# Will this change to a Trainium2 kernel pass its check?

The kernel runs 3 model parts in a row (tinystar, lstm, stablelm) on the 8 cores of one Trainium2 chip. It is written with Tile and Bass and kept as a source tree under src/, which a build step joins into one file. The check builds it, runs it in the instruction-level simulator with the race detector on, and compares the outputs with a reference. The source before the change passes.

## The change

~~~diff
--- a/src/duet.py
+++ b/src/duet.py
@@ -11,8 +11,12 @@
         self.own, self.vectors, self.ins = lanes.dma(), vectors, ins
     def turn(self, n):
         return lambda s: self.keys.turn(s, n)
-    def pump(self, n):
-        return lambda s: self.stream.pump(s, n)
+    def pump(self, n, behind=False):
+        def piece(s):
+            if behind:
+                s.sp.wait(s.dve, s.dve.n)
+            self.stream.pump(s, n)
+        return piece
     def drive(self, i, quarters, step=(0, 1)):
         return lambda s: cell.drive(s, self.arena, self.c, self.ls, i, quarters, step)
     def second_drive(self, s):
@@ -26,12 +30,16 @@
         return piece
     def own_inputs(self, s):
         project.own_columns(s, self.c, self.ls, s.dve)
-    def product(self, i):
-        return lambda s: project.product(s, self.arena, self.c, self.ls, i, 7)
-    def turned_rows(self, i):
-        return lambda s: project.turned(s, self.arena, self.c, self.ls, i, 7)
-    def first_rows(self, s):
-        project.first_rows(s, self.arena, self.c, self.ls, 6)
+    def own_rows(self, *steps):
+        def piece(s):
+            for n in steps:
+                project.rows(s, self.arena, self.c, self.ls, n, 7, s.act)
+        return piece
+    def first_rows(self, n):
+        def piece(s):
+            project.rows(s, self.arena, self.c, self.ls, n, 7, s.dve)
+            project.first_rows(s, self.arena, self.ls, n, 6)
+        return piece
     def statistics(self, s):
         heads.statistics(s, self.sl)
     def own_columns(self, s):
@@ -64,14 +72,14 @@
         low, high = (0, 1), (2, 3)
         return (
             (self.second_drive, self.pump(3), self.drive(1, low), self.turn(6)),
-            (self.drive(1, high), self.own_inputs, self.columns, self.pump(2), self.drive(2, low), self.turn(2), self.decode.prepare),
-            (self.product(0), self.drive(2, (2,)), self.first_rows, self.pump(2), self.drive(2, (3,)), self.turned_rows(0), self.turn(4)),
+            (self.drive(1, high), self.own_inputs, self.columns, self.pump(2), self.first_rows(0), self.drive(2, low), self.turn(2), self.decode.prepare),
+            (self.first_rows(1), self.pump(2, behind=True), self.drive(2, high), self.turn(4)),
             (self.statistics, self.drive(3, low + high)),
             (self.own_columns, self.pump(2), self.qkv(0), self.qkv(1), self.rotate),
-            (self.pump(4), self.queries, self.product(1), self.scores(0), self.turned_rows(1), self.rows(0)),
-            (self.pump(4), self.product(2), self.scores(1), self.scores(2), self.rows(1), self.weigh(0), self.weigh(1), self.rows(2), self.spread(0), self.spread(1)),
+            (self.pump(4), self.queries, self.own_rows(2, 3), self.scores(0), self.rows(0)),
+            (self.pump(4), self.own_rows(4, 5), self.scores(1), self.scores(2), self.rows(1), self.weigh(0), self.weigh(1), self.rows(2), self.spread(0), self.spread(1)),
             (self.scores(3), self.rows(3), self.weigh(2), self.weigh(3), self.qkv(2), self.mixed(0), self.mixed(1), self.spread(2),
-             self.taken(0), self.finished(0), self.spread(3), self.mixed(2), self.mixed(3)),
+             self.taken(0), self.finished(0), self.spread(3), self.own_rows(6), self.mixed(2), self.mixed(3)),
         )
     def sends(self):
         ls, sl, out = self.ls, self.sl, self.outputs
@@ -97,13 +105,10 @@
         with Section(lanes, "mix") as s:
             self.taken(1)(s)
             self.finished(1)(s)
-            self.turned_rows(2)(s)
-            self.product(3)(s)
+            self.own_rows(7)(s)
         for half in range(2):
             self.exchange.gather(sl.mixall[half][:].rearrange("p r u b -> p r (u b)"), sl.mixt[half][:].rearrange("p u b -> p (u b)"))
         output.run(lanes, arena, sl, 0)
-        with Section(lanes, "rows") as s:
-            self.turned_rows(3)(s)
         output.run(lanes, arena, sl, 1)
         rows = [outputs.rows(ls, i) for i in (2, 3)]
         last = [(sl.y2all[half][part], sl.y2[half][part], lambda r, half=half, part=part: sl.y2all[half][part, r, :], range(8))
--- a/src/lstm/load.py
+++ b/src/lstm/load.py
@@ -9,11 +9,12 @@
     return view[:, bass.ds(pid, 1)]
 def loads(ins, c, p):
     bias = ins["lstm_b_in"].rearrange("(o g c u) -> o g c u", o=1, g=4, c=8)
-    b_in = Load(p.b_in, *((p.b_in[0:1, q * P:(q + 1) * P], bias[:, q, bass.ds(c.pid, 1), :].rearrange("o c u -> o (c u)")) for q in range(4)))
+    b_row = own(c.pid, ins["lstm_b_o"].rearrange("(o c n) -> o c n", o=1, c=8)).rearrange("o c n -> o (c n)")
+    b_in = Load(p.b_in, *((p.b_in[0:1, q * P:(q + 1) * P], bias[:, q, bass.ds(c.pid, 1), :].rearrange("o c u -> o (c u)")) for q in range(4)),
+                (p.b_in[0:1, 4 * P:], b_row))
     c0 = own(c.pid, ins["lstm_c0"].rearrange("b (c u) -> b c u", c=8)).rearrange("b c u -> b (c u)")
-    b_row = own(c.pid, ins["lstm_b_o"].rearrange("(o c n) -> o c n", o=1, c=8)).rearrange("o c n -> o (c n)")
     w_own = own(c.pid, ins["lstm_w_o"].rearrange("(k p) (c u) -> p c k u", p=P, c=8)).rearrange("p c k u -> p (c k) u")
     h0 = [Load(t, (t[:], ins["lstm_h0"][:, i * HID // 2:(i + 1) * HID // 2])) for i, t in enumerate(p.h0)]
     return [gate_columns(c.pid, p.w_back, ins["lstm_w_back"]), gate_columns(c.pid, p.w_in, ins["lstm_w_in"]), *h0, Load(p.c0, (p.c0[:], c0)),
-            Load(p.b_row, (p.b_row[:], b_row)), b_in, Load(p.w_own, (p.w_own[:], w_own))]
+            b_in, Load(p.w_own, (p.w_own[:], w_own))]
 
--- a/src/lstm/plan.py
+++ b/src/lstm/plan.py
@@ -18,13 +18,12 @@
         self.gate = act.take("ls_gate", [P, 4, SEQS], F32)
         self.prod = act.take("ls_prod", [P, 2, SEQS], F32)
         self.xsend = act.take("ls_xsend", [P, STEPS, FT, PER], BF16)
-        self.yt = act.take("ls_yt", [P, 2, SEQS], BF16)
         self.y1 = [act.take(f"ls_y1{i}", [SEQS, 2, P], BF16) for i in range(4)]
         self.y0 = arena.region("act", skip=46080).take("y0", [P, FT * P], BF16)
         const = arena.region("const", skip=11 * 1024)
         self.w_own = const.take("ls_w_own", [P, KT, P], BF16)
-        self.b_in = const.take("ls_b_in", [P, 4 * P], BF16)
-        self.b_own = const.take("ls_b_own", [P, 1], F32)
+        self.b_in = const.take("ls_b_in", [P, 5 * P], BF16)
+        self.natural = const.take("ls_natural", [SEQS, SEQS], BF16)
         raw = arena.region("raw")
         self.w_in = raw.take("ls_w_in", [P, KT, 4 * P], BF16)
         self.w_back = raw.take("ls_w_back", [P, KT, 4 * P], BF16)
@@ -32,6 +31,5 @@
         self.h0 = [keys.take(f"ls_h0{i}", [SEQS, HID // 2], BF16) for i in range(2)]
         late = arena.region("ring", skip=62 * 1024)
         self.c0 = late.take("ls_c0", [SEQS, P], BF16)
-        self.b_row = late.take("ls_b_row", [1, P], BF16)
         self.first = late.take("ls_first", [P, P], BF16)
 
--- a/src/lstm/project.py
+++ b/src/lstm/project.py
@@ -1,44 +1,39 @@
 import concourse.bass as bass
 from src.common import moves
-from src.common.types import P, Act
+from src.common.types import P
 from src.lstm.config import AHEAD, FT, KT, PER, SEQS
+FIRST = (slice(0, SEQS), slice(SEQS, P))
 def own_columns(s, c, p, lane):
+    copy = s.lanes.nc.scalar.copy if lane is s.act else s.lanes.nc.vector.tensor_copy
     for i, n in enumerate(AHEAD):
         src = p.xt[i][:].rearrange("p r (n f b) -> p n f r b", f=FT, b=PER)[:, :, bass.ds(c.pid % FT, 1)]
         out = p.xown[:, i:i + n, :].rearrange("p n (f r b) -> p n f r b", f=1, r=8)
-        lane.mark((s.lanes.nc.scalar.copy if lane is s.act else s.lanes.nc.vector.tensor_copy)(out, src))
-    s.done(lane, p.xown, *p.xt)
-def product(s, arena, c, p, i, bank):
-    nc = s.lanes.nc
-    ps = arena.bank(bank)[:, 0:2 * SEQS]
-    s.claim(s.pe, bank)
+        lane.mark(copy(out, src))
+    lane.mark(copy(p.natural[:].rearrange("p (b r) -> p r b", r=8), c.ident[0:SEQS, 0:SEQS].rearrange("p (r b) -> p r b", r=8)))
+    s.give(p.xown.name, lane)
+    s.done(lane, p.xown, p.natural, c.ident, *p.xt)
+def rows(s, arena, c, p, n, bank, lane):
+    nc, i, t = s.lanes.nc, *divmod(n, 2)
+    ps = arena.bank(bank)[0:SEQS, 0:P]
+    s.claim(s.pe, bank, p.xown.name)
     for k in range(KT):
-        nc.tensor.matmul(ps, lhsT=p.w_own[:, k, :], rhs=p.state[i][:, :, k, :], start=k == 0, stop=False)
-    last = nc.tensor.matmul(ps, lhsT=c.ident[:], rhs=p.xown[:, 2 * i:2 * i + 2, :], start=False, stop=True)
-    s.act.wait(s.pe, s.pe.mark(last))
-    s.claim(s.act, "yt read")
-    for t in range(2):
-        out, src = p.yt[:, t, :].rearrange("p (b r) -> p r b", r=8), ps[:, t * SEQS:(t + 1) * SEQS].rearrange("p (r b) -> p r b", r=8)
-        last = nc.scalar.activation(out, src, Act.Identity, bias=p.b_own[:, 0:1])
-    n = s.act.mark(last)
-    s.give(bank, s.act)
-    s.give("yt", s.act, n)
-    s.done(s.pe, p.w_own, p.state[i], p.xown, c.ident, arena.pairs[bank // 2])
-    s.done(s.act, p.yt, p.b_own, arena.pairs[bank // 2])
-def turned(s, arena, c, p, i, bank):
-    ps = arena.bank16(bank)[0:SEQS, 0:2 * P]
-    s.claim(s.pe, bank, "yt")
-    n = moves.turn(s, c, ps, [p.yt[:, t, :] for t in range(2)])
-    s.give("yt read", s.pe, n)
-    s.give(bank, s.act, moves.copy_after(s, s.act, p.y1[i][:].rearrange("p t u -> p (t u)"), ps, (s.pe, n)))
-    s.done(s.pe, p.yt, c.ident, arena.pairs[bank // 2])
-    s.hand(s.act, p.y1[i])
-    s.done(s.act, arena.pairs[bank // 2])
-def first_rows(s, arena, c, p, bank):
-    ps = arena.bank16(bank)[:, 0:P]
-    s.claim(s.pe, bank, "yt")
-    n = moves.turn(s, c, ps, [p.yt[:].rearrange("p t b -> p (t b)")[:, 0:P]])
-    s.give(bank, s.dve, moves.copy_after(s, s.dve, p.first[:], ps, (s.pe, n)))
-    s.done(s.pe, p.yt)
+        nc.tensor.matmul(ps, lhsT=p.state[i][:, t, k, :], rhs=p.w_own[:, k, :], start=k == 0, stop=False)
+    nc.tensor.matmul(ps, lhsT=p.xown[:, n, :], rhs=c.ident[:], start=False, stop=False)
+    k = s.pe.mark(nc.tensor.matmul(ps, lhsT=c.ones[:, 0:SEQS], rhs=p.b_in[:, 4 * P:], start=False, stop=True))
+    s.done(s.pe, p.w_own, p.state[i], p.xown, p.b_in, c.ident, c.ones, arena.pairs[bank // 2])
+    k = moves.copy_after(s, lane, p.y1[i][:, t, :], ps, (s.pe, k))
+    s.give(bank, lane, k)
+    s.give(("rows", n), lane, k)
+    s.hand(lane, p.y1[i])
+    s.done(lane, arena.pairs[bank // 2])
+def first_rows(s, arena, p, n, bank):
+    nc, part = s.lanes.nc, FIRST[n]
+    ps = arena.bank(bank)[part, 0:P]
+    s.claim(s.pe, bank, ("rows", n))
+    n = s.pe.mark(nc.tensor.matmul(ps, lhsT=p.natural[:, 0:part.stop - part.start], rhs=p.y1[0][:, n, :], start=True, stop=True))
+    s.give(bank, s.dve, moves.copy_after(s, s.dve, p.first[part, :], ps, (s.pe, n)))
+    s.hand(s.pe, p.y1[0])
+    s.done(s.pe, p.natural, arena.pairs[bank // 2])
     s.hand(s.dve, p.first)
+    s.done(s.dve, arena.pairs[bank // 2])
 
--- a/src/lstm/start.py
+++ b/src/lstm/start.py
@@ -29,12 +29,10 @@
     moves.copy_after(s, s.dve, by_core(p.h0t[:]), natural(ps[:, 0:KT * SEQS]), (s.pe, n))
     s.hand(s.dve, p.h0t)
     ps = arena.bank16(5)
-    nc.tensor.transpose(ps[:, 0:SEQS], p.c0[:], c.ident[0:SEQS, 0:SEQS])
-    n = s.pe.mark(nc.tensor.transpose(ps[:, SEQS:SEQS + 1], p.b_row[:], c.ident[0:1, 0:1]))
+    n = s.pe.mark(nc.tensor.transpose(ps[:, 0:SEQS], p.c0[:], c.ident[0:SEQS, 0:SEQS]))
     moves.copy_after(s, s.act, by_core(p.cell[0][:].unsqueeze(1)), natural(ps[:, 0:SEQS]), (s.pe, n))
-    moves.copy(s, s.act, p.b_own[:], ps[:, SEQS:SEQS + 1])
     cell.fold(s, p)
-    s.done(s.pe, *p.h0, p.c0, p.b_row, c.ident, arena.pairs[2])
+    s.done(s.pe, *p.h0, p.c0, c.ident, arena.pairs[2])
     s.done(s.dve, arena.pairs[2])
-    s.done(s.act, p.cell[0], p.b_own, arena.pairs[2])
+    s.done(s.act, p.cell[0], arena.pairs[2])
 
--- a/src/outputs.py
+++ b/src/outputs.py
@@ -5,21 +5,21 @@
     def __init__(self, nc, outs, pid):
         self.nc, self.outs, self.pid = nc, outs, pid
         self.y0 = nc.dram_tensor("y0all", [P, 8, D], BF16)
-        self.y1 = [nc.dram_tensor(f"y1all{i}", [SEQS, 8, 2 * P], BF16) for i in range(STEPS // 2)]
+        self.y1 = [nc.dram_tensor(f"y1all{i}", [SEQS, 2, 8 * P], BF16) for i in range(STEPS // 2)]
     def buffers(self):
         return [self.y0[:, :, :], *(t[:, :, :] for t in self.y1)]
     def tokens(self, ls, *cores):
         return self.y0[:, cores[0]:cores[-1] + 1, :], ls.y0[:], lambda r: self.y0[:, r, :], cores
     def rows(self, ls, i):
-        return self.y1[i][:, :, :], ls.y1[i][:].rearrange("b t u -> b (t u)"), lambda r: self.y1[i][:, r, :], range(8)
+        return self.y1[i][:, :, :], ls.y1[i][:], lambda r: self.y1[i][:, :, r * P:(r + 1) * P], range(8)
     def store_tokens(self):
         self.nc.sync.dma_start(out=self.outs[0].rearrange("(i c) d -> i c d", c=8), in_=self.y0[:, :, :], max_dma_last_dim=512,
                                cond=self.pid < 1)
     def store_rows(self, i):
-        for k in range(2):
-            first = (2 * i + k) * SEQS
-            rows = self.outs[1][first:first + SEQS, :].rearrange("b (r u) -> b r u", u=P)
-            self.nc.sync.dma_start(out=rows, in_=self.y1[i][:, :, k * P:(k + 1) * P], cond=self.pid < 1)
+        for t in range(2):
+            first = (2 * i + t) * SEQS
+            rows = self.outs[1][first:first + SEQS, :].rearrange("(b r) n -> r b n", r=8)
+            self.nc.sync.dma_start(out=rows, in_=self.y1[i][:, t, :].rearrange("(r b) n -> r b n", r=8), cond=self.pid < 1)
     def store_last(self, y2, half):
         rows = slice(half * 64, half * 64 + 64)
         self.nc.sync.dma_start(out=self.outs[2][rows, :], in_=y2[rows].rearrange("b r n -> b (r n)"), cond=self.pid < 1)
--- a/src/schedule.py
+++ b/src/schedule.py
@@ -28,11 +28,11 @@
     for i, slot in ((0, 5), (2, 2), (4, 3), (6, 4)):
         for load in values[i:i + 2]:
             load.over(slots[slot])
-    w_back, w_in, h0a, h0b, c0, b_row, b_in, w_own = lstm_load.loads(ins, c, ls)
+    w_back, w_in, h0a, h0b, c0, b_in, w_own = lstm_load.loads(ins, c, ls)
     for slot, loads in ((0, w_q), (1, w_k), (6, (c0, *w_v))):
         for load in loads:
             load.over(slots[slot])
-    return [*first, *second[:3], w_back, w_in, h0a, h0b, b_in, w_own, *second[3:], c0, b_row, *values[:2], *keys[:12], *w_q, *keys[12:15], *w_v, *w_k,
+    return [*first, *second[:3], w_back, w_in, h0a, h0b, b_in, w_own, *second[3:], c0, *values[:2], *keys[:12], *w_q, *keys[12:15], *w_v, *w_k,
             keys[15], *values[2:12], *w_o, *values[12:]]
 def run(tc, ins, outs):
     nc = tc.nc
--- a/src/tinystar/layers.py
+++ b/src/tinystar/layers.py
@@ -3,7 +3,7 @@
 def run(lanes, arena, c, p, stream, exchange, ins, vectors, y, tail, keys):
     gap = start.run(lanes, arena, c, p, stream, ins, *vectors)
     for l in range(LAYERS):
-        project.run(lanes, arena, c, p, l, stream, ((5, 0), (2, 4))[l])
+        project.run(lanes, arena, c, p, l, stream, ((5, 0), (2, 3))[l])
         exchange.gather(p.kvall[l][:], p.kv[:])
         if l == 0:
             start.later(lanes, arena, c, p, gap)
~~~

## Review

The diff moves the projection of the LSTM rows to a new function rows in src/lstm/project.py and places its pieces in the steps table of src/duet.py. The table depends on how sections, sends and pieces run. Question: in src/duet.py, what order do the pieces and the sends of y1 have before the change?

~~~text
$ cat -n src/duet.py | sed -n '1,80p'
1	from src.common import norm
2	from src.common.order import Section
3	from src.common.types import Act
4	from src.common.warm import warm
5	from src.lstm import cell, project, start, steps
6	from src.stablelm import attend, heads, load, output
7	class Duet:
8	    def __init__(self, lanes, arena, c, ls, sl, keys, stream, exchange, ins, vectors):
9	        self.lanes, self.arena, self.c, self.ls, self.sl, self.stream, self.exchange = lanes, arena, c, ls, sl, stream, exchange
10	        self.keys, self.decode = keys, attend.Decode(lanes.nc, arena, c, sl)
11	        self.own, self.vectors, self.ins = lanes.dma(), vectors, ins
12	    def turn(self, n):
13	        return lambda s: self.keys.turn(s, n)
14	    def pump(self, n):
15	        return lambda s: self.stream.pump(s, n)
16	    def drive(self, i, quarters, step=(0, 1)):
17	        return lambda s: cell.drive(s, self.arena, self.c, self.ls, i, quarters, step)
18	    def second_drive(self, s):
19	        self.drive(0, range(4), (1,))(s)
20	    def columns(self, s):
21	        load.columns(s, self.arena, self.c, self.sl, 4)
22	    def warm(self, n):
23	        def piece(s):
24	            warm(s, self.arena, 5, self.c.ident[:], self.ls.w_back[:, 0, :], n)
25	            s.done(s.pe, self.c.ident)
26	        return piece
27	    def own_inputs(self, s):
28	        project.own_columns(s, self.c, self.ls, s.dve)
29	    def product(self, i):
30	        return lambda s: project.product(s, self.arena, self.c, self.ls, i, 7)
31	    def turned_rows(self, i):
32	        return lambda s: project.turned(s, self.arena, self.c, self.ls, i, 7)
33	    def first_rows(self, s):
34	        project.first_rows(s, self.arena, self.c, self.ls, 6)
35	    def statistics(self, s):
36	        heads.statistics(s, self.sl)
37	    def own_columns(self, s):
38	        load.own_input(s, self.c, self.sl, self.own)
39	    def qkv(self, part):
40	        return lambda s: heads.project(s, self.arena, self.c, self.sl, part)
41	    def rotate(self, s):
42	        heads.rotate(s, self.sl)
43	    def queries(self, s):
44	        heads.spread(s, self.arena, self.c, self.sl, self.decode)
45	    def scores(self, g):
46	        return lambda s: self.decode.scores(s, g)
47	    def rows(self, *groups):
48	        return lambda s: self.decode.rows(s, *groups)
49	    def weigh(self, g):
50	        return lambda s: self.decode.weigh(s, g)
51	    def spread(self, g):
52	        return lambda s: self.decode.spread(s, g)
53	    def mixed(self, g):
54	        return lambda s: self.decode.mix(s, g)
55	    def taken(self, half):
56	        def piece(s):
57	            self.decode.take(s, 2 * half)
58	            self.decode.take(s, 2 * half + 1)
59	            self.decode.new_weights(s, half)
60	        return piece
61	    def finished(self, half):
62	        return lambda s: self.decode.finish(s, half)
63	    def pieces(self):
64	        low, high = (0, 1), (2, 3)
65	        return (
66	            (self.second_drive, self.pump(3), self.drive(1, low), self.turn(6)),
67	            (self.drive(1, high), self.own_inputs, self.columns, self.pump(2), self.drive(2, low), self.turn(2), self.decode.prepare),
68	            (self.product(0), self.drive(2, (2,)), self.first_rows, self.pump(2), self.drive(2, (3,)), self.turned_rows(0), self.turn(4)),
69	            (self.statistics, self.drive(3, low + high)),
70	            (self.own_columns, self.pump(2), self.qkv(0), self.qkv(1), self.rotate),
71	            (self.pump(4), self.queries, self.product(1), self.scores(0), self.turned_rows(1), self.rows(0)),
72	            (self.pump(4), self.product(2), self.scores(1), self.scores(2), self.rows(1), self.weigh(0), self.weigh(1), self.rows(2), self.spread(0), self.spread(1)),
73	            (self.scores(3), self.rows(3), self.weigh(2), self.weigh(3), self.qkv(2), self.mixed(0), self.mixed(1), self.spread(2),
74	             self.taken(0), self.finished(0), self.spread(3), self.mixed(2), self.mixed(3)),
75	        )
76	    def sends(self):
77	        ls, sl, out = self.ls, self.sl, self.outputs
78	        first = lambda cores, *rows: [lambda: self.exchange.to_first(*(out.rows(ls, i) for i in rows), kept=[out.tokens(ls, *cores)])]
79	        steps = [first((0, 1)), first((2, 3)), [lambda: self.exchange.gather(sl.x[:], ls.first[:])], first((4,)), first((5,), 0), first((6,)),
80	                 first((7,), 1) + [lambda: out.store_rows(0)]]
~~~

Lines 65 to 74 of src/duet.py showed the eight piece tuples, and lines 76 to 80 showed that sl.x is gathered from ls.first in the third send list and row pair 0 in the fifth. The end of the class was not shown. The diff calls s.claim, s.give, s.done, s.hand with Section from src.common.order (line 2). Question: how do these methods order accesses, and does hand or done allow two writers?

~~~text
$ cat -n src/common/order.py | sed -n '1,80p'
1	class Lane:
2	    def __init__(self, engine, sem):
3	        self.engine, self.sem, self.n, self.seen = engine, sem, 0, {}
4	    def mark(self, inst, by=1):
5	        inst.then_inc(self.sem, by)
6	        self.n += by
7	        return self.n
8	    def wait(self, other, n):
9	        if n > self.seen.get(other, 0):
10	            self.engine.wait_ge(other.sem, n)
11	            self.seen[other] = n
12	    def wait_self(self):
13	        self.wait(self, self.n)
14	class Lanes:
15	    def __init__(self, tc, dmas):
16	        nc = tc.nc
17	        self.tc, self.nc = tc, nc
18	        self.spare = [tc.alloc_semaphore(f"dma{i}") for i in range(dmas)]
19	        self.pe = Lane(nc.tensor, tc.alloc_semaphore("lane_pe"))
20	        self.act = Lane(nc.scalar, tc.alloc_semaphore("lane_act"))
21	        self.dve = Lane(nc.vector, tc.alloc_semaphore("lane_dve"))
22	        self.pool = Lane(nc.gpsimd, tc.alloc_semaphore("lane_pool"))
23	        self.sp = Lane(nc.sync, None)
24	        self.dmas = []
25	    def dma(self):
26	        lane = Lane(None, self.spare.pop(0))
27	        self.dmas.append(lane)
28	        return lane
29	class Section:
30	    def __init__(self, lanes, name):
31	        self.lanes, self.name, self.keys, self.credits, self.arrivals = lanes, name, {}, {}, {}
32	        self.ends, self.hands, self.banks = {}, [], {}
33	        self.pe, self.act, self.dve, self.pool, self.sp = lanes.pe, lanes.act, lanes.dve, lanes.pool, lanes.sp
34	    def _all(self):
35	        return [self.pe, self.act, self.dve, self.pool, self.sp, *self.lanes.dmas]
36	    def __enter__(self):
37	        for lane in self._all():
38	            lane.n, lane.seen = 0, {}
39	        self.guard = self.lanes.tc.tile_critical(name=self.name, done=self.keys)
40	        self.guard.__enter__()
41	        return self
42	    def done(self, lane, *tensors):
43	        self.banks.update({(lane, t.name): (lane.n, t) for t in tensors if t.name.startswith("banks")})
44	        self.ends.setdefault(lane, {}).update((t.name, t) for t in tensors if not t.name.startswith("banks"))
45	    def hand(self, lane, *tensors, skip=0):
46	        self.hands.append((lane, lane.n + skip, tensors))
47	    def alone(self, c, lane, *tensors):
48	        self.hand(lane, *tensors)
49	        lane.mark(lane.engine.copy(c.spark[:], c.minus_half[:]) if lane is self.act else lane.engine.engine_nop())
50	    def early(self, lane, *tensors):
51	        lane.engine.clobber_nop([lane.engine.lower_ap(t[:]) for t in tensors])
52	    def give(self, what, lane, n=None):
53	        self.credits.setdefault(what, []).append((lane, lane.n if n is None else n))
54	    def claim(self, lane, *what):
55	        for one in what:
56	            for other, n in self.credits.pop(one, ()):
57	                lane.wait(other, n)
58	    def arrived(self, lane, tensor):
59	        for dma, n in self.arrivals.get(tensor.name, ()):
60	            lane.wait(dma, n)
61	    def load(self, lane, out, in_, *tensors, engine=None, run=None):
62	        cap = {"max_dma_last_dim": run} if run else {}
63	        n = lane.mark((engine or self.lanes.nc.sync).dma_start(out=out, in_=in_, **cap), 16)
64	        if tensors:
65	            self.done(lane, *tensors)
66	        return n
67	    def __exit__(self, *args):
68	        if args[0] is None:
69	            for (lane, _), (n, bank) in self.banks.items():
70	                self.keys.setdefault((lane.sem, n), []).append(bank[:])
71	            for lane, n, tensors in self.hands:
72	                self.keys.setdefault((lane.sem, min(n, lane.n)), []).extend(t[:] for t in tensors)
73	            for lane in self._all():
74	                if lane.n:
75	                    self.keys.setdefault((lane.sem, lane.n), []).extend(t[:] for t in self.ends.get(lane, {}).values())
76	        return self.guard.__exit__(*args)
~~~

The diff uses steps from src.lstm (src/duet.py line 5) to run these pieces. Question: in src/lstm/steps.py, where do the pieces and sends stand in each step relative to the state tiles and the banks?

~~~text
$ cat -n src/lstm/steps.py | sed -n '1,60p'
1	from src.common.order import Section
2	from src.common.warm import warm
3	from src.lstm import cell
4	def run(lanes, arena, c, p, n, exchange, pieces, after):
5	    i, t = divmod(n, 2)
6	    with Section(lanes, f"step{n}") as s:
7	        s.early(s.pe, arena.pairs[i % 2])
8	        s.early(s.act, p.gate, p.prod, arena.pairs[i % 2])
9	        s.early(s.dve, p.gate, p.prod, *p.cell, p.send[t])
10	        if n == 0:
11	            for q in cell.ORDER:
12	                cell.back(s, arena, p, 0, 0, q, p.h0t)
13	            warm(s, arena, 4, c.ident[:], p.w_back[:, 0, :], 8)
14	            s.done(s.pe, c.ident)
15	            def add(q):
16	                cell.drive(s, arena, c, p, 0, (q,), (0,))
17	                return s.pe.n
18	            state = p.h0t
19	        else:
20	            state = p.state[(n - 1) // 2]
21	            add = lambda q: s.pe.mark(cell.back(s, arena, p, i, t, q, state[:, (n - 1) % 2]))
22	        cell.advance(s, arena, p, i, t, add)
23	        s.give(p.w_back.name, s.pe)
24	        s.done(s.pe, p.w_back, arena.pairs[i % 2])
25	        s.hand(s.pe, state)
26	        s.sp.wait(s.dve, s.dve.n)
27	        for piece in pieces:
28	            piece(s)
29	    exchange.gather(p.state[i][:, t], p.send[t][:])
30	    for piece in after:
31	        piece()
~~~

src/common/order.py lines 52 to 57 showed that claim pops credits, lines 45 to 46 that hand fixes the count present then, and lines 69 to 75 that done tensors other than banks close at the last count of their lane; two writers are not excluded there. src/lstm/steps.py lines 26 to 29 showed SP waiting for DVE before the pieces and the state gather after the section. The hazards opened include these: w_own or b_in read in step 1 before its load; rows 1 to 127 of the wider b_in unwritten; natural, first and y1 at new offsets; SP blocked by the wait on DVE; the DRAM layout. Question: what does the LSTM plan place in each region?

~~~text
$ cat -n src/lstm/plan.py | sed -n '1,40p'
1	from src.common.types import BF16, F32, P
2	from src.lstm.config import AHEAD, FT, HID, KT, PER, SEQS, STEPS
3	class Plan:
4	    def inputs(self, n, k):
5	        src = self.xt[0] if n == 0 else self.xt[1]
6	        return src[:].rearrange("p r (n f b) -> p n f r b", f=FT, b=PER)[:, max(n - 1, 0), k]
7	    def __init__(self, arena):
8	        early = arena.region("act", skip=3072)
9	        self.xt = [early.take(f"ls_xt{i}", [P, 8, n * FT * PER], BF16) for i, n in enumerate(AHEAD)]
10	        act = arena.region("act", skip=12 * 1024)
11	        self.state = [act.take(f"ls_state{i}", [P, 2, KT, SEQS], BF16) for i in range(4)]
12	        h0t = act.at
13	        self.h0t = act.take("ls_h0t", [P, KT, SEQS], BF16)
14	        self.xown = arena.place("ls_xown", [P, STEPS, SEQS], BF16, h0t)
15	        act = arena.region("act", skip=36 * 1024)
16	        self.send = [act.take(f"ls_send{i}", [P, SEQS], BF16) for i in range(2)]
17	        self.cell = [act.take(f"ls_cell{i}", [P, SEQS], F32) for i in range(2)]
18	        self.gate = act.take("ls_gate", [P, 4, SEQS], F32)
19	        self.prod = act.take("ls_prod", [P, 2, SEQS], F32)
20	        self.xsend = act.take("ls_xsend", [P, STEPS, FT, PER], BF16)
21	        self.yt = act.take("ls_yt", [P, 2, SEQS], BF16)
22	        self.y1 = [act.take(f"ls_y1{i}", [SEQS, 2, P], BF16) for i in range(4)]
23	        self.y0 = arena.region("act", skip=46080).take("y0", [P, FT * P], BF16)
24	        const = arena.region("const", skip=11 * 1024)
25	        self.w_own = const.take("ls_w_own", [P, KT, P], BF16)
26	        self.b_in = const.take("ls_b_in", [P, 4 * P], BF16)
27	        self.b_own = const.take("ls_b_own", [P, 1], F32)
28	        raw = arena.region("raw")
29	        self.w_in = raw.take("ls_w_in", [P, KT, 4 * P], BF16)
30	        self.w_back = raw.take("ls_w_back", [P, KT, 4 * P], BF16)
31	        keys = arena.region("keys", skip=60 * 1024 + P)
32	        self.h0 = [keys.take(f"ls_h0{i}", [SEQS, HID // 2], BF16) for i in range(2)]
33	        late = arena.region("ring", skip=62 * 1024)
34	        self.c0 = late.take("ls_c0", [SEQS, P], BF16)
35	        self.b_row = late.take("ls_b_row", [1, P], BF16)
36	        self.first = late.take("ls_first", [P, P], BF16)
~~~

From the diff hunk in src/lstm/project.py, the bias matmul reads all partitions of b_in and of c.ones. Question: where are b_in and ones cleared or sized, which sizes are SEQS, HID, AHEAD, where are region, over and pump defined, and who else in src/tinystar takes bytes from the const, act and ring regions?

~~~text
$ grep -rnE 'b_in\b|\bones\b|^(SEQS|PER|HID|KT|STEPS|FT|AHEAD)|SEQS, |def (region|pump|over|take|copy_after|bank|bank16|to_first|gather)|region\("(const|act|ring)' src
src/duet.py:14:    def pump(self, n):
src/duet.py:55:    def taken(self, half):
src/outputs.py:2:from src.lstm.config import SEQS, STEPS
src/outputs.py:8:        self.y1 = [nc.dram_tensor(f"y1all{i}", [SEQS, 8, 2 * P], BF16) for i in range(STEPS // 2)]
src/outputs.py:21:            rows = self.outs[1][first:first + SEQS, :].rearrange("b (r u) -> b r u", u=P)
src/tinystar/config.py:3:KT = D // 128
src/tinystar/start.py:31:    gap = arena.region("act", skip=36 * 1024).take("gap", [P, 2 * P], F32)
src/tinystar/plan.py:6:        act = arena.region("act")
src/tinystar/plan.py:11:        act = arena.region("act", skip=12 * 1024)
src/tinystar/plan.py:35:        self.tokens = arena.region("act", skip=37 * 1024).take("ts_tokens", [P, D], BF16)
src/tinystar/plan.py:36:        const = arena.region("const", skip=2048)
src/tinystar/plan.py:38:        late = arena.region("act", skip=43904)
src/tinystar/plan.py:46:        ring = arena.region("ring")
src/tinystar/ffn.py:15:def bank(arena, h):
src/tinystar/ffn.py:22:    n = s.pe.mark(nc.tensor.matmul(out, lhsT=c.ones[:, 0:P], rhs=p.rows[l][:, row + part.start:row + part.stop], start=False, stop=stop))
src/tinystar/ffn.py:82:        s.done(s.pe, *x, p.mix, p.rows[l], c.ones, c.ident)
src/tinystar/ffn.py:104:        s.done(s.pe, p.ht, p.htx[l], *downs, p.hid, *p.x, p.rows[l], c.ones, c.ident, *pairs)
src/tinystar/ffn.py:122:        s.done(s.pe, p.hid, p.partx, *p.x, p.rows[l], c.ident, c.ones)
src/schedule.py:31:    w_back, w_in, h0a, h0b, c0, b_row, b_in, w_own = lstm_load.loads(ins, c, ls)
src/schedule.py:35:    return [*first, *second[:3], w_back, w_in, h0a, h0b, b_in, w_own, *second[3:], c0, b_row, *values[:2], *keys[:12], *w_q, *keys[12:15], *w_v, *w_k,
src/schedule.py:44:    c = Consts(lanes, arena, first, (*ts.rows, ls.b_in, sl.bias))
src/common/moves.py:12:def copy_after(s, lane, out, in_, *counts):
src/common/arena.py:15:    def take(self, name, shape, dtype):
src/common/arena.py:31:    def region(self, name, skip=0):
src/common/arena.py:34:    def bank(self, i, n=1):
src/common/arena.py:37:    def bank16(self, i, n=1):
src/common/stream.py:8:    def over(self, *tensors):
src/common/stream.py:26:    def take(self):
src/common/stream.py:36:    def pump(self, s, n=1):
src/common/consts.py:7:        region = arena.region("const")
src/common/consts.py:9:        self.ones = region.take("ones", [P, 2 * P], BF16)
src/common/consts.py:23:            s.dve.mark(nc.vector.memset(self.ones[:], 1.0))
src/common/consts.py:32:            s.done(s.dve, self.ident, self.ones, self.minus_half, ident32, *rows)
src/common/exchange.py:17:    def gather(self, every, mine, pattern="R p f -> S p R f", hold=False):
src/common/exchange.py:29:    def to_first(self, *sends, kept=(), settle=None):
src/lstm/config.py:1:STEPS, SEQS, HID = 8, 96, 1024
src/lstm/config.py:2:KT = HID // 128
src/lstm/config.py:3:FT = 6
src/lstm/config.py:6:AHEAD = (1, STEPS - 1)
src/lstm/start.py:32:    nc.tensor.transpose(ps[:, 0:SEQS], p.c0[:], c.ident[0:SEQS, 0:SEQS])
(74 lines in all)
~~~

src/lstm/plan.py lines 15 to 22 and src/lstm/config.py lines 1 to 3, with PER taken as 12, place y1 after send 2*192, cell 2*384, gate 1536, prod 768 and xsend 8*6*12*2 = 1152 bytes, so at 36864 + 4608 = 41472 of act instead of 41856. src/common/consts.py line 23 sets ones to 1.0 and src/schedule.py line 44 gives b_in to Consts. The capped grep did not show the StableLM plan. Question: which TinyStar tiles lie in the act and const regions, per src/tinystar/plan.py?

~~~text
$ cat -n src/tinystar/plan.py | sed -n '1,62p'
1	from src.common.stream import Slots
2	from src.common.types import BF16, F32, P
3	from src.tinystar.config import B_Q, D, E, G_M, GROUPS, JT, KT, LAYERS, UT, VECTORS
4	class Plan:
5	    def __init__(self, arena):
6	        act = arena.region("act")
7	        self.x = [act.take(f"ts_x{name}", [P, D], BF16) for name in ("h", "l")]
8	        self.kvall = [act.take("ts_kvall0", [P, 8, P], BF16)]
9	        wkv = [act.at]
10	        self.wkv = [act.take("ts_wkv0", [P, KT, P], BF16)]
11	        act = arena.region("act", skip=12 * 1024)
12	        self.kvall.append(act.take("ts_kvall1", [P, 8, P], BF16))
13	        wkv.append(act.at)
14	        self.wkv.append(act.take("ts_wkv1", [P, KT, P], BF16))
15	        self.xn = act.take("ts_xn", [P, D], BF16)
16	        self.ht = act.take("ts_ht", [P, KT, P], BF16)
17	        self.qt = act.take("ts_qt", [P, GROUPS, 512], BF16)
18	        self.kt = act.take("ts_kt", [P, JT, P], BF16)
19	        self.kv = act.take("ts_kv", [P, P], BF16)
20	        self.vrow = act.take("ts_vrow", [P, JT, P], BF16)
21	        self.vt = act.take("ts_vt", [P, JT, E + 2], BF16)
22	        self.st = act.take("ts_st", [P, 2, 6], F32)
23	        self.mv = act.take("ts_mv", [P, 2], F32)
24	        self.rstd = act.take("ts_rstd", [P, 1], F32)
25	        self.top = act.take("ts_top", [P, 12], BF16)
26	        pt = act.at
27	        self.pt = [act.take(f"ts_pt{i}", [P, 512], BF16) for i in range(4)]
28	        self.htx = [arena.place(f"ts_htx{l}", [P, KT, P], BF16, at) for l, at in enumerate(wkv)]
29	        self.part, self.partx = (arena.place(f"ts_{name}", [P, D], BF16, pt + at) for name, at in (("part", 0), ("partx", 2048)))
30	        self.inv = act.take("ts_inv", [P, 4], F32)
31	        self.quotient = act.take("ts_quotient", [P, 4, E], BF16)
32	        self.mix = act.take("ts_mix", [P, KT, P], BF16)
33	        self.x32 = act.take("ts_x32", [P, D], F32)
34	        self.hid = act.take("ts_hid", [P, 2, UT, P], BF16)
35	        self.tokens = arena.region("act", skip=37 * 1024).take("ts_tokens", [P, D], BF16)
36	        const = arena.region("const", skip=2048)
37	        self.mask = const.take("ts_mask", [P, 2 * P], BF16)
38	        late = arena.region("act", skip=43904)
39	        assert act.at <= late.at
40	        self.maskt = late.take("ts_maskt", [P, 2, P], BF16)
41	        self.rows = [const.take(f"ts_rows{l}", [P, 2 * D], BF16) for l in range(LAYERS)]
42	        self.vrows = [const.take(f"ts_vrows{l}", [VECTORS - B_Q, P], BF16) for l in range(LAYERS)]
43	        self.vec16 = [const.take(f"ts_vec16{l}", [P, G_M], BF16) for l in range(LAYERS)]
44	        self.other16 = [const.take(f"ts_other16{l}", [P, B_Q - G_M], BF16) for l in range(LAYERS)]
45	        self.vec = [const.take(f"ts_vec{l}", [P, VECTORS], F32) for l in range(LAYERS)]
46	        ring = arena.region("ring")
47	        self.slots = Slots([ring.take(f"ts_w{i}", [P, 6, D], BF16) for i in range(7)])
~~~

The diff moves tiles of the act, const and ring regions, and the previous grep was cut at 40 lines. Question: in src/stablelm, which places and regions are taken, with what skips and sizes?

~~~text
$ grep -rnE 'region\(|\.take\(f?"|\.place\(|^[A-Z_, ]+ = ' src/stablelm
src/stablelm/config.py:1:BATCH, D, HEADS, E, PAST = 128, 2048, 4, 64, 128
src/stablelm/config.py:2:HALF = D // 2
src/stablelm/config.py:3:KT = D // 128
src/stablelm/config.py:4:OWN = HEADS * E
src/stablelm/config.py:5:RUN = 4 * E
src/stablelm/config.py:6:GROUPS, PER = 4, 32
src/stablelm/config.py:7:CHUNK = 8
src/stablelm/config.py:8:PARTS = PER // CHUNK
src/stablelm/config.py:9:ROT = 8
src/stablelm/config.py:10:EPS = 1e-6
src/stablelm/config.py:11:SCALE = 0.125
src/stablelm/plan.py:3:KB = 1024
src/stablelm/plan.py:4:VALUES = (("ring", 45 * KB), ("ring", 18 * KB), ("ring", 27 * KB), ("ring", 36 * KB), ("raw", 0), ("ring", 0), ("keys", 0), ("keys", 8 * KB))
src/stablelm/plan.py:7:        const = arena.region("const", skip=14 * KB + 512)
src/stablelm/plan.py:8:        self.rows = const.take("sl_rows", [2 * KT, P], BF16)
src/stablelm/plan.py:9:        self.vec = const.take("sl_vec", [P, 2 * KT], F32)
src/stablelm/plan.py:10:        self.bias = const.take("sl_bias", [P, 3 * OWN], BF16)
src/stablelm/plan.py:11:        self.cs16 = const.take("sl_cs16", [P, 4, ROT], BF16)
src/stablelm/plan.py:12:        self.cs = const.take("sl_cs", [P, 4, ROT], F32)
src/stablelm/plan.py:13:        self.stack = const.take("sl_stack", [P, OWN // HEADS], BF16)
src/stablelm/plan.py:14:        self.place = const.take("sl_place", [P, PER], F32)
src/stablelm/plan.py:15:        self.quarter = const.take("sl_quarter", [P, GROUPS], F32)
src/stablelm/plan.py:16:        self.w = [arena.region("ring", skip=skip * KB).take(f"sl_w{n}", [P, KT, OWN], BF16) for n, skip in (("q", 0), ("k", 9), ("v", 54))]
src/stablelm/plan.py:17:        self.w_o = arena.region("ring", skip=9 * KB).take("sl_w_o", [P, KT, OWN], BF16)
src/stablelm/plan.py:18:        keys = arena.region("keys")
src/stablelm/plan.py:19:        self.keys = [keys.take(f"sl_k{i}", [P, CHUNK, P, 2], BF16) for i in range(BATCH // CHUNK)]
src/stablelm/plan.py:20:        keys = arena.region("keys", skip=P)
src/stablelm/plan.py:21:        self.raw = [keys.take(f"sl_raw{i}", [P, CHUNK, RUN], BF16) for i in range(BATCH // CHUNK)]
src/stablelm/plan.py:23:        self.values = [arena.region(name, skip=skip).take(f"sl_v{i}", [P, CHUNK, RUN], BF16) for i, (name, skip) in enumerate(places)]
src/stablelm/plan.py:24:        early = arena.region("act")
src/stablelm/plan.py:25:        self.x = early.take("sl_x", [P, 8, P], BF16)
src/stablelm/plan.py:26:        self.xown = early.take("sl_xown", [P, OWN], BF16)
src/stablelm/plan.py:27:        self.st = early.take("sl_st", [P, 2, 6], F32)
src/stablelm/plan.py:28:        self.mv = early.take("sl_mv", [P, 2], F32)
src/stablelm/plan.py:29:        self.rstd = early.take("sl_rstd", [P, 1], F32)
src/stablelm/plan.py:30:        self.stat = early.take("sl_stat", [P, 8, GROUPS], F32)
src/stablelm/plan.py:31:        self.ht = arena.region("act", skip=26112).take("sl_ht", [P, KT, P], BF16)
src/stablelm/plan.py:32:        early = arena.region("act", skip=26112 + 4 * KB)
src/stablelm/plan.py:33:        self.qkv = early.take("sl_qkv", [P, 3 * OWN], F32)
src/stablelm/plan.py:34:        self.rot = early.take("sl_rot", [P, 2, 8 * 2 * ROT], F32)
(64 lines in all)
~~~

The two results just printed concern bytes; another hazard is a load that has not landed, since src/duet.py line 15 calls stream.pump and the diff adds a wait of SP in front of it. Question: in src/common/stream.py, how are over, take and pump ordered, and what does a Load with five parts or a reused slot wait for?

~~~text
$ cat -n src/common/stream.py | sed -n '1,70p'
1	RING = 10
2	RUN, LONG = 512, 1536
3	def split(out, in_, n):
4	    return [(out[:, i:i + n], in_[:, i:i + n]) for i in range(0, out.shape[1], n)]
5	class Load:
6	    def __init__(self, tensor, *copies, run=None):
7	        self.tensor, self.copies, self.names, self.run = tensor, copies, [tensor.name], run
8	    def over(self, *tensors):
9	        self.names += [t.name for t in tensors]
10	        return self
11	class Slots:
12	    def __init__(self, tensors):
13	        self.tensors, self.put, self.got = tensors, 0, 0
14	    def free(self, s, *tensors):
15	        s.hand(s.pe, *tensors)
16	        for t in tensors:
17	            s.give(t.name, s.pe)
18	    def load(self, view, run=RUN):
19	        self.put += 1
20	        t = self.tensors[(self.put - 1) % len(self.tensors)]
21	        return Load(t, *split(t[:], view, 1 if run == RUN else 2), run=run)
22	    def halves(self, low, high, run=RUN):
23	        load, n = self.load(low), 1 if run == RUN else 2
24	        half = load.tensor.shape[0] // 2
25	        return Load(load.tensor, *split(load.tensor[0:half], low, n), *split(load.tensor[half:], high, n), run=run)
26	    def take(self):
27	        self.got += 1
28	        return self.tensors[(self.got - 1) % len(self.tensors)]
29	class Stream:
30	    def __init__(self, lanes):
31	        self.lanes = lanes
32	        self.rings = [lanes.dma() for i in range(RING)]
33	        self.loads, self.sent = [], 0
34	    def add(self, loads):
35	        self.loads += loads
36	    def pump(self, s, n=1):
37	        for load in self.loads[self.sent:self.sent + n]:
38	            lane = self.rings[self.sent % RING]
39	            s.sp.wait(lane, lane.n)
40	            s.claim(s.sp, *load.names)
41	            for out, in_ in load.copies:
42	                s.load(lane, out, in_, run=load.run)
43	            s.hand(lane, load.tensor)
44	            s.arrivals.setdefault(load.tensor.name, []).append((lane, lane.n))
45	            self.sent += 1
~~~

src/common/stream.py lines 36 to 45 showed pump sending a fixed number of loads and claiming only credits given so far. Const ends at 11264 + 2048 + 1280 + 192 = 14784, under 14848 of src/stablelm/plan.py line 7. TinyStar and StableLM act bytes near 41472 remain open. Because b_row leaves the list in src/schedule.py, each later load moves one place forward. Question: where are pump counts fixed or computed?

~~~text
$ grep -rnE '\.pump\(|Load\(|gaps?\b.*stream|\.sent|len\(.*loads|\.give\(|claim\(s\.(pe|sp)|range\(.*turn' src
src/duet.py:15:        return lambda s: self.stream.pump(s, n)
src/duet.py:66:            (self.second_drive, self.pump(3), self.drive(1, low), self.turn(6)),
src/duet.py:67:            (self.drive(1, high), self.own_inputs, self.columns, self.pump(2), self.drive(2, low), self.turn(2), self.decode.prepare),
src/duet.py:68:            (self.product(0), self.drive(2, (2,)), self.first_rows, self.pump(2), self.drive(2, (3,)), self.turned_rows(0), self.turn(4)),
src/duet.py:70:            (self.own_columns, self.pump(2), self.qkv(0), self.qkv(1), self.rotate),
src/duet.py:71:            (self.pump(4), self.queries, self.product(1), self.scores(0), self.turned_rows(1), self.rows(0)),
src/duet.py:72:            (self.pump(4), self.product(2), self.scores(1), self.scores(2), self.rows(1), self.weigh(0), self.weigh(1), self.rows(2), self.spread(0), self.spread(1)),
src/tinystar/layers.py:4:    gap = start.run(lanes, arena, c, p, stream, ins, *vectors)
src/tinystar/start.py:35:        stream.pump(s, 1)
src/tinystar/start.py:37:        stream.pump(s, 1)
src/tinystar/project.py:47:        s.claim(s.pe, bank)
src/tinystar/project.py:58:            s.give(bank, lane)
src/tinystar/project.py:72:        stream.pump(s, loads[0])
src/tinystar/project.py:78:        s.claim(s.pe, 5)
src/tinystar/project.py:81:        stream.pump(s, loads[1])
src/tinystar/ffn.py:81:        stream.pump(s, loads[0])
src/tinystar/ffn.py:107:        stream.pump(s, loads[1])
src/tinystar/ffn.py:121:        stream.pump(s, loads[2])
src/tinystar/attend.py:135:        stream.pump(s, loads)
src/tinystar/load.py:10:    return Load(p.wkv[l], (p.wkv[l][:, :, 0:E], view("tinystar_w_k")), (p.wkv[l][:, :, E:P], view("tinystar_w_v")))
src/tinystar/load.py:39:    s.give(bank, s.dve, s.dve.mark(nc.vector.tensor_copy(p.vec[l][:, B_KV:B_KV + 1], ps[:, HEADS:n])))
src/common/norm.py:21:    s.claim(s.pe, bank)
src/common/warm.py:2:    s.claim(s.pe, bank)
src/common/stream.py:17:            s.give(t.name, s.pe)
src/common/stream.py:21:        return Load(t, *split(t[:], view, 1 if run == RUN else 2), run=run)
src/common/stream.py:25:        return Load(load.tensor, *split(load.tensor[0:half], low, n), *split(load.tensor[half:], high, n), run=run)
src/common/stream.py:33:        self.loads, self.sent = [], 0
src/common/stream.py:37:        for load in self.loads[self.sent:self.sent + n]:
src/common/stream.py:38:            lane = self.rings[self.sent % RING]
src/common/stream.py:40:            s.claim(s.sp, *load.names)
src/common/stream.py:45:            self.sent += 1
src/lstm/project.py:14:    s.claim(s.pe, bank)
src/lstm/project.py:24:    s.give(bank, s.act)
src/lstm/project.py:25:    s.give("yt", s.act, n)
src/lstm/project.py:30:    s.claim(s.pe, bank, "yt")
src/lstm/project.py:32:    s.give("yt read", s.pe, n)
src/lstm/project.py:33:    s.give(bank, s.act, moves.copy_after(s, s.act, p.y1[i][:].rearrange("p t u -> p (t u)"), ps, (s.pe, n)))
src/lstm/project.py:39:    s.claim(s.pe, bank, "yt")
src/lstm/project.py:41:    s.give(bank, s.dve, moves.copy_after(s, s.dve, p.first[:], ps, (s.pe, n)))
src/lstm/cell.py:13:    s.claim(s.pe, ("gates", i % 2))
(72 lines in all)
~~~

The results so far left open how the shifted load list is sent and whether b_in is cleared whole. The hunk in src/schedule.py removes b_row from the returned list at line 35. Question: in src/schedule.py, which loads does each slot precede, and what runs before the steps?

~~~text
$ cat -n src/schedule.py | sed -n '1,78p'
1	from src.common.arena import Arena
2	from src.common.consts import Consts
3	from src.common.exchange import Exchange
4	from src.common.order import Lanes
5	from src.common.stream import RING, Stream, split
6	from src.duet import Duet
7	from src.outputs import Outputs
8	from src.lstm import load as lstm_load
9	from src.lstm import start as lstm_start
10	from src.lstm.config import STEPS
11	from src.lstm.plan import Plan as LstmPlan
12	from src.stablelm import load as stablelm_load
13	from src.stablelm.keys import Keys
14	from src.stablelm.plan import Plan as StablelmPlan
15	from src.tinystar import layers as tinystar
16	from src.tinystar import load as tinystar_load
17	from src.tinystar.plan import Plan as TinystarPlan
18	SENDS = 2 + 2 * 2 + 2 + STEPS + 6 + 1 + STEPS // 2 + 2 + 2 + 1
19	DMAS = RING + 5
20	def all_loads(ins, c, ts, ls, sl):
21	    first, second = tinystar_load.loads(ins, ts, 0), tinystar_load.loads(ins, ts, 1)
22	    keys = stablelm_load.cache(sl.raw, ins["stablelm_k_past"], lambda out, src: split(out, src, 4))
23	    values = stablelm_load.cache(sl.values, ins["stablelm_v_past"], lambda out, src: split(out, src, 4))
24	    w_q, w_k, w_v, w_o = stablelm_load.weights(ins, sl)
25	    slots = ts.slots.tensors
26	    for i, load in enumerate(values[12:]):
27	        load.over(sl.keys[i])
28	    for i, slot in ((0, 5), (2, 2), (4, 3), (6, 4)):
29	        for load in values[i:i + 2]:
30	            load.over(slots[slot])
31	    w_back, w_in, h0a, h0b, c0, b_row, b_in, w_own = lstm_load.loads(ins, c, ls)
32	    for slot, loads in ((0, w_q), (1, w_k), (6, (c0, *w_v))):
33	        for load in loads:
34	            load.over(slots[slot])
35	    return [*first, *second[:3], w_back, w_in, h0a, h0b, b_in, w_own, *second[3:], c0, b_row, *values[:2], *keys[:12], *w_q, *keys[12:15], *w_v, *w_k,
36	            keys[15], *values[2:12], *w_o, *values[12:]]
37	def run(tc, ins, outs):
38	    nc = tc.nc
39	    arena, lanes = Arena(nc), Lanes(tc, DMAS)
40	    ts, ls, sl = TinystarPlan(arena), LstmPlan(arena), StablelmPlan(arena)
41	    stream = Stream(lanes)
42	    def first(s, c):
43	        tinystar_load.first(s, ins, c, ts, lanes.dma())
44	    c = Consts(lanes, arena, first, (*ts.rows, ls.b_in, sl.bias))
45	    outputs = Outputs(nc, outs, c.pid)
46	    stream.add(all_loads(ins, c, ts, ls, sl))
47	    keys, vectors = Keys(sl), [lanes.dma() for _ in range(2)]
48	    buffers = [*(t[:] for t in (*ts.kvall, *ts.htx, ts.partx, *ls.xt, *ls.state, sl.x, *sl.mixall, *sl.y2all)), *outputs.buffers()]
49	    with Exchange(tc, SENDS, buffers) as exchange:
50	        hand_over = lambda s, ready: lstm_start.turned(s, arena, c, ls, ready)
51	        tinystar.run(lanes, arena, c, ts, stream, exchange, ins, vectors, ls.y0, hand_over, keys)
52	        Duet(lanes, arena, c, ls, sl, keys, stream, exchange, ins, vectors[0]).run(outputs)
~~~

src/schedule.py line 44 clears b_in through Consts, and the diff lowers the layer 1 count in src/tinystar/layers.py from 4 to 3 where line 35 of src/schedule.py loses b_row; the exact boundary was not shown. The diff newly uses banks 6 and 7 in step 1 and bank 7 in step 7 between spread(3) and mixed(2). Question: which banks do the StableLM pieces claim, hold and give?

~~~text
$ grep -rnE 'bank|claim\(|give\(|    def |^def |pairs' src/stablelm/attend.py
7:    def __init__(self, nc, arena, c, p):
10:    def note(self, s, lane, *key):
12:    def follow(self, s, lane, *key):
15:    def prepare(self, s):
19:    def scores(self, s, g):
20:        nc, p, bank = self.nc, self.p, SCORES[g]
21:        s.claim(s.pe, bank)
22:        ps = self.arena.bank(bank)[:, 0:P].rearrange("p (h b) -> p h b", b=PER)
24:            s.claim(s.pe, ("turned", keys.name))
34:            s.give(keys.name, s.pe)
35:        s.done(s.pe, p.qx, self.arena.pairs[bank // 2], *p.keys[PARTS * g:PARTS * (g + 1)])
36:    def turned_scores(self, g):
37:        return self.arena.bank(SCORES[g])[:, P:2 * P]
38:    def rows(self, s, *groups):
42:            counts.append(moves.copy(s, s.act, p.scores[:, g, :], self.arena.bank(SCORES[g])[:, 0:P]))
43:            s.done(s.act, p.scores, self.arena.pairs[SCORES[g] // 2])
48:            s.done(s.pe, p.scores, self.arena.pairs[SCORES[g] // 2], self.c.ident32)
49:    def weigh(self, s, g):
50:        nc, p, pair = self.nc, self.p, self.arena.pairs[SCORES[g] // 2]
59:        s.give(SCORES[g], s.act)
63:    def spread(self, s, g):
85:    def mix(self, s, g):
86:        nc, p, bank = self.nc, self.p, MIX[g]
87:        s.claim(s.pe, bank)
89:        ps = self.arena.bank(bank)[:, 0:8 * PER]
98:        s.done(s.pe, p.px[g], self.arena.pairs[bank // 2], *p.values[PARTS * g:PARTS * (g + 1)])
99:    def take(self, s, g):
100:        p, pair = self.p, self.arena.pairs[MIX[g] // 2]
101:        src = self.arena.bank(MIX[g])[:, 0:8 * PER].rearrange("p (b h s) -> p s h b", h=HEADS, s=2)
107:            s.give(MIX[g], lane)
109:    def new_weights(self, s, half):
114:        s.claim(s.pe, 6)
115:        s.give(6, s.dve, regroup(s, self.p, self.arena.bank(6), self.p.stat[:, 5, :], self.p.stat[:, 6, :], half, rows))
116:    def finish(self, s, half):
121:        s.claim(s.pe, 2 + half)
122:        ps = self.arena.bank(2 + half)[rows, 0:OWN]
126:        s.done(s.pe, self.arena.pairs[1])
129:        s.claim(s.dve, "qkv")
135:        s.done(s.dve, self.arena.pairs[1])
136:        s.claim(s.pe, 7)
(44 lines in all)
~~~

src/stablelm/attend.py lines 21, 59, 87, 107 and 114 to 136 claim and give banks through SCORES, MIX, 2 + half, 6 and 7, and line 89 keeps a mixed bank until take gives it at line 107; the bank numbers were not shown. Question: which numbers do SCORES and MIX hold, and which lines of src/stablelm claim and give banks 6 and 7, which the moved rows share?

~~~text
$ grep -rnE '^(SCORES|MIX)|^[A-Z]+.* = \(|claim\(s\.|s\.give\(|arena\.bank[0-9]*\(|(banks?|b) = |wait\(' src/stablelm
src/stablelm/output.py:8:        ps, pair = arena.bank(2 + 2 * half)[rows, 0:OWN], arena.pairs[1 + half]
src/stablelm/output.py:13:        s.dve.wait(s.pe, n)
src/stablelm/plan.py:4:VALUES = (("ring", 45 * KB), ("ring", 18 * KB), ("ring", 27 * KB), ("ring", 36 * KB), ("raw", 0), ("ring", 0), ("keys", 0), ("keys", 8 * KB))
src/stablelm/plan.py:51:        self.mixb = late.take("sl_mixb", [P, OWN], BF16)
src/stablelm/attend.py:5:SCORES = MIX = (4, 5, 0, 1)
src/stablelm/attend.py:14:            lane.wait(other, n)
src/stablelm/attend.py:20:        nc, p, bank = self.nc, self.p, SCORES[g]
src/stablelm/attend.py:21:        s.claim(s.pe, bank)
src/stablelm/attend.py:22:        ps = self.arena.bank(bank)[:, 0:P].rearrange("p (h b) -> p h b", b=PER)
src/stablelm/attend.py:24:            s.claim(s.pe, ("turned", keys.name))
src/stablelm/attend.py:34:            s.give(keys.name, s.pe)
src/stablelm/attend.py:37:        return self.arena.bank(SCORES[g])[:, P:2 * P]
src/stablelm/attend.py:42:            counts.append(moves.copy(s, s.act, p.scores[:, g, :], self.arena.bank(SCORES[g])[:, 0:P]))
src/stablelm/attend.py:45:            s.pe.wait(s.act, n)
src/stablelm/attend.py:56:        s.act.wait(s.dve, n)
src/stablelm/attend.py:59:        s.give(SCORES[g], s.act)
src/stablelm/attend.py:78:        s.act.wait(s.dve, s.dve.n)
src/stablelm/attend.py:86:        nc, p, bank = self.nc, self.p, MIX[g]
src/stablelm/attend.py:87:        s.claim(s.pe, bank)
src/stablelm/attend.py:89:        ps = self.arena.bank(bank)[:, 0:8 * PER]
src/stablelm/attend.py:101:        src = self.arena.bank(MIX[g])[:, 0:8 * PER].rearrange("p (b h s) -> p s h b", h=HEADS, s=2)
src/stablelm/attend.py:107:            s.give(MIX[g], lane)
src/stablelm/attend.py:114:        s.claim(s.pe, 6)
src/stablelm/attend.py:115:        s.give(6, s.dve, regroup(s, self.p, self.arena.bank(6), self.p.stat[:, 5, :], self.p.stat[:, 6, :], half, rows))
src/stablelm/attend.py:121:        s.claim(s.pe, 2 + half)
src/stablelm/attend.py:122:        ps = self.arena.bank(2 + half)[rows, 0:OWN]
src/stablelm/attend.py:129:        s.claim(s.dve, "qkv")
src/stablelm/attend.py:133:        s.dve.wait(s.pe, n)
src/stablelm/attend.py:136:        s.claim(s.pe, 7)
src/stablelm/attend.py:137:        s.pe.wait(s.dve, n)
src/stablelm/attend.py:138:        out = self.arena.bank16(7)[:, 0:P]
src/stablelm/attend.py:140:        s.give(7, s.dve, moves.copy_after(s, s.dve, p.mixt[half][:].rearrange("p u b -> p (u b)"), out, (s.pe, n)))
src/stablelm/load.py:16:    ps = arena.bank16(bank)[:, 0:n]
src/stablelm/load.py:29:    s.dve.wait(s.pe, k)
src/stablelm/heads.py:4:TURNED = (range(0, 5), range(5, 8))
src/stablelm/heads.py:17:        n = norm.turn(s, c, 6 + h, arena.bank16(6 + h), [p.xn[:, k * P:(k + 1) * P] for k in TURNED[h]], max(ready))
src/stablelm/heads.py:18:        lane.wait(s.pe, n)
src/stablelm/heads.py:22:    ps = arena.bank16(6 + h)
src/stablelm/heads.py:26:    s.give(6 + h, lane)
src/stablelm/heads.py:27:    s.give(("ht", h), lane)
(55 lines in all)
~~~

src/stablelm/attend.py line 5 showed SCORES and MIX as banks 4, 5, 0, 1; bank 7 is claimed at line 136 and given at line 140, and heads.py line 26 gives banks 6 and 7. Whether keys.turn uses any bank was not shown by the cut output. No hazard read to its end fires; open are, among others, the act neighbours of y1, keys.turn, PSUM partition 96 and the exchange. Does the check confirm a pass?

## Verdict

1. The change computes sequence-major rows straight from state, adds the bias by matmul, permutes the first 128 rows with natural, and moves reordering to the DRAM stores.
2. Order: the credits for yt ordered rows before. Now claim of xown, of the bank and of ("rows", n) does, through order.py 52-57; s.give frees both banks at the count that copy_after returns.
3. State: step 1 reads state[0][:, 0], gathered after step 0 (steps.py 29); the gather after step 1 writes the other half. rows(1) to rows(7) follow their gathers.
4. Bytes: const ends at 11264+2048+1280+192=14784, below 14848. first follows c0 in the ring. y1 moves to 41472; StableLM neighbours there were partly unread, and Tile likely orders them.
5. b_in is in the list given to Consts (schedule.py 44), and ones is 1.0; the clearing line itself was not read, so unwritten rows are likely zero.
6. Streams: b_row leaves the list and the layer 1 count in src/tinystar/layers.py drops from 4 to 3, so duet loads stay likely the same. w_own and b_in precede second[3:].
7. SP in step 2 waits for DVE copies that depend on PE and earlier gathers; no line read makes them need that pump. This wait weighs most and likely resolves.
8. Whether keys.turn uses any bank, the partition 96 output and the exchange shapes stay open, likely sound.

Forecast: passes.

## The check

~~~text
tile_stack_tinystar_lstm_stablelm.py: 35 modules, 1712 lines
Relative error of output 0 in the simulator: 4.566e-03
Relative error of output 1 in the simulator: 4.888e-03
Relative error of output 2 in the simulator: 5.971e-03
1 passed
~~~

## What the pass rests on

The check passed with relative errors 4.566e-03, 4.888e-03 and 5.971e-03, so a pass is confirmed; the open points stay unread. The order in first_rows of src/lstm/project.py looks most load-bearing, since PE reads y1[0] there right after DVE fills it. Question: does the check report an access fault when the claim of ("rows", n) is taken away and the bank claim stays?

rows, called by the first_rows piece of src/duet.py, copies the PSUM result of bank 7 into y1[0][:, t] on DVE and gives ("rows", n); in src/lstm/project.py first_rows claims that credit on PE before its permuting matmul reads y1[0]. Its bank 6 claim names another buffer, and inside a Section such orders come from explicit waits. Without the credit PE may read y1[0] as soon as its own bias matmul is issued, before the DVE copy. The read in step 1 should meet unwritten bytes or be reported as a race with the copy.

~~~diff
--- a/src/lstm/project.py
+++ b/src/lstm/project.py
@@ -29,7 +29,7 @@
 def first_rows(s, arena, p, n, bank):
     nc, part = s.lanes.nc, FIRST[n]
     ps = arena.bank(bank)[part, 0:P]
-    s.claim(s.pe, bank, ("rows", n))
+    s.claim(s.pe, bank)
     n = s.pe.mark(nc.tensor.matmul(ps, lhsT=p.natural[:, 0:part.stop - part.start], rhs=p.y1[0][:, n, :], start=True, stop=True))
     s.give(bank, s.dve, moves.copy_after(s, s.dve, p.first[part, :], ps, (s.pe, n)))
     s.hand(s.pe, p.y1[0])
~~~

The build should succeed and the simulator should stop in step 1 on y1[0] (ls_y10): most likely a RaceCondition between the DVE copy and the PE matmul, otherwise an uninitialized or conflicting read of that tensor.

~~~text
tile_stack_tinystar_lstm_stablelm.py: 35 modules, 1712 lines
E   concourse.bass_interp.WorkerFailure: Worker process crashed during simulation: 1 (exit code 1), 2 (exit code 1), 3 (exit code 1), 4 (exit code 1), 5 (exit code 1), 6 (exit code 1), 7 (exit code 1)
E   Worker 1 raised RuntimeError: Attempt to read data for sbuf tensor timed_kernel/ls_y10_159 (id: 72) accessed memory that's potentially conflicting with
E     - timed_kernel/ts_hid_123 (debug: Some(OpDebugInfo(OpDebugInfoData { op_name: None, tensorizer_id: None, filename: Some("tile_stack_tinystar_lstm_stablelm.py"), lineno: Some(40), bass_funcname: Some("common_arena__Arena.place"), kernel_name: Some("test_tile_stack_tinystar_lstm_stablelm:timed_kernel"), 
E    [len(self.mem_ids) = 184]
E   caused by RuntimeError: in instruction I-3173: OpDebugInfo(OpDebugInfoData { op_name: None, tensorizer_id: None, filename: Some("tile_stack_tinystar_lstm_stablelm.py"), lineno: Some(408), bass_funcname: Some("lstm_project__first_rows"), kernel_name: Some("test_tile_stack_tinystar_lstm_stablelm:timed_kernel"), 
E   (The other workers' errors are in this exception's `raised`, and on stderr.)
1 failed
~~~

## Why

In src/lstm/project.py, rows copies its PSUM result into y1[0] and gives ("rows", n) at the count of that copy; the pieces of src/duet.py that call first_rows run this copy on DVE. first_rows claims the credit on PE before its permuting matmul reads y1[0]. With the claim the check passed. With only that claim removed, worker 1 stopped in first_rows: the read of ls_y10 met bytes potentially conflicting with ts_hid. The runs do not isolate the other parts of the change, such as the SP wait on DVE, the new offsets or the DRAM layout.

In the source before the change and in the version that passed, first_rows claimed on PE both its bank and the credit for the tile it read (yt, then y1[0]); in the failed run it claimed the bank alone.

Read before the verdict: src/duet.py:1-80, src/common/order.py:1-80, src/lstm/steps.py:1-60, src/lstm/plan.py:1-40, src/tinystar/plan.py:1-62, src/common/stream.py:1-70, src/schedule.py:1-78.
